# Will this change to a Trainium2 kernel pass its check?

The kernel runs 3 model parts in a row (lintf, moonenc, read2) on the 8 cores of one Trainium2 chip. It is written with Tile and Bass and kept as a source tree under src/, which a build step joins into one file. The check builds it, runs it in the instruction-level simulator with the race detector on, and compares the outputs with a reference. The source before the change passes.

## The change

~~~diff
--- a/src/lintf/merge.py
+++ b/src/lintf/merge.py
@@ -14,10 +14,10 @@
         mm.chain(pe, banks.bank(K.pairs, n)[:96, :], [(K.c.ident1[:], L.xo[:, 512 * n : 512 * n + 512])], stop=False)
 def columns(K):
     pe, act, c = K.pe, K.act, K.c
-    pe.wait_ge(K.vec, 2)
+    pe.wait_ge(K.lm.ac2, mix.AC["turned"][1])
     for n in ("l.b_mup", "m.g_a0", "m.g_m0", "m.g_a1", "m.g_m1"):
         pe.wait_ge(K.ring[N[n] % RING], 16 * (N[n] // RING + 1))
-    up, gains = banks.half(K.pairs, 6)[:, :8], banks.half(K.pairs, 4)[: MC.KP, :16]
+    up, gains = banks.half(K.pairs, 4)[:, :8], banks.half(K.pairs, 7)[: MC.KP, :16]
     vectors.turn(pe, c, up, C.VEC_UP, 1, 512, 4)
     vectors.turn(pe, c, gains, MC.VEC, 4, MC.D, MC.KB).then_inc(K.vec, 1)
     act.wait_ge(K.vec, 3)
--- a/src/lintf/mix.py
+++ b/src/lintf/mix.py
@@ -10,7 +10,7 @@
     pe, act, L, M = K.pe, K.act, K.l, K.lm
     tiles = TURNED_K[g]
     out = banks.half(K.pairs, KTURN[g])
-    pe.wait_ge(M.dv1, DONE[1]["k"] if g else 29)
+    pe.wait_ge(M.dv1, DONE[1]["k"] if g else 32)
     if g:
         pe.wait_ge(M.dv2, 2)
     mm.turn(pe, K.c.ident, [(out[:, n * P : (n + 1) * P], L.kT[:, c * P : (c + 1) * P]) for n, c in enumerate(tiles)]).then_inc(M.pe2, 1)
@@ -21,7 +21,7 @@
     pe, L, M = K.pe, K.l, K.lm
     pe.wait_ge(M.dv1, DONE[g]["q"])
     if g == 0:
-        pe.wait_ge(M.ac1, 22)
+        pe.wait_ge(M.ac1, 19)
     for i in range(3):
         tok = slice((3 * g + i) * P, (3 * g + i + 1) * P)
         for h in range(2):
@@ -42,7 +42,7 @@
     act.wait_ge(K.made, 11)
     pe.wait_ge(M.ac2, AC["k"][g])
     pe.wait_ge(M.ac1, V[g])
-    pe.wait_ge(*((M.ac2, AC["states"][0]) if g else (M.ac1, 24)))
+    pe.wait_ge(*((M.ac2, AC["states"][0]) if g else (M.ac1, 21)))
     acc = banks.bank(K.pairs, 1)
     for s in slots:
         out = acc[:, (s - slots[0]) * 130 : (s - slots[0] + 1) * 130]
--- a/src/lintf/norm1.py
+++ b/src/lintf/norm1.py
@@ -3,6 +3,10 @@
 from src.common.stream import RING
 from src.lintf import config as C
 from src.order import N
+BASE, ROWS = (0, 4, 8, 12, 21, 25), (5, 9, 13, 20, 26, 29)
+def arrived(M, first, j):
+    act, by_act, by_dve = {0: (5, 3, 11), 1: (6, 8, 15), 3: (4, 18, 27)}[first]
+    return (M.ac1, by_act + j) if j < act else (M.dv1, by_dve + j)
 def columns(K):
     pe, act, c = K.pe, K.act, K.c
     for n in ("g_a", "b_a", "g_m", "b_m"):
@@ -20,19 +24,21 @@
     stats(K, 0)
     for i in range(C.TILES):
         mv, mean, var, rstd = L.mv[:, i], L.mv[:, i, 0:1], L.mv[:, i, 1:2], L.rstd[:, i : i + 1]
-        base = 4 * i + (2 if i > 3 else 0)
+        base = BASE[i]
         dve.wait_ge(M.dv1, max(base, 1))
         dve.bn_aggr(mv, L.st[:, i % 2]).then_inc(M.dv1, 1)
         dve.wait_ge(M.dv1, base + 2)
         dve.tensor_scalar(var, var, C.EPS, None, OP.add).then_inc(M.dv1, 1)
         pool.wait_ge(M.dv1, base + 3)
         norm.inverse(pool, rstd, var, K.c.half[:]).then_inc(M.po1, 1)
+        if i == 3:
+            out(K, range(1), dve, range(5, 8))
         if i < 5:
             stats(K, i + 1)
         dve.wait_ge(M.po1, i + 1)
         if i < 2:
             norm.minus(dve, L.nmr[:, i : i + 1], mean, rstd).then_inc(M.dv1, 1)
-            act.wait_ge(M.dv1, 4 * i + 5)
+            act.wait_ge(M.dv1, ROWS[i])
             norm.center_act(act, L.xh[:, i, :], L.x[:, i, :], L.nmr[:, i : i + 1], rstd).then_inc(M.ac1, 1)
         else:
             if i > 2:
@@ -42,17 +48,17 @@
             out(K, range(1, 3), dve, (6, 7))
 def turns(K, i):
     pe, L, M = K.pe, K.l, K.lm
-    pe.wait_ge(M.ac1 if i < 2 else M.dv1, i + 1 if i < 2 else (13, 17, 23, 26)[i - 2])
+    pe.wait_ge(M.ac1 if i < 2 else M.dv1, i + 1 if i < 2 else ROWS[i])
     x = L.xh[:, i % 3, :].rearrange("p (c j) -> p j c", j=8)
     for j in range(8):
         if i == 3 and j % 2 == 0:
-            pe.wait_ge(M.ac1 if j < 6 else M.dv1, 12 + j if j < 6 else 19)
+            pe.wait_ge(*arrived(M, 1, j + 1))
         last = mm.turn(pe, K.c.ident, [(turned(K, j, range(i, i + 1)), x[:, j, :])])
     last.then_inc(M.pe1, 1)
 def turned(K, j, tiles):
     first = tiles[0]
     if first == 0:
-        return banks.half(K.pairs, 7)[:, j * P : (j + 1) * P]
+        return banks.half(K.pairs, 7 - j // 5)[:, (j % 5) * P : (j % 5 + 1) * P]
     at, width = (first - 1, 2) if first < 3 else (first - 3, 3)
     at = ((j % 2) * width + at) * P
     return banks.half(K.pairs, j // 2)[:, at : at + len(tiles) * P]
--- a/src/lintf/program.py
+++ b/src/lintf/program.py
@@ -17,12 +17,9 @@
     norm1.turns(K, 0)
     norm1.columns(K)
     spin(4, 3)
+    norm1.out(K, range(1), K.act, range(5))
     norm1.turns(K, 1)
-    merge.columns(K)
-    spin(5, 2)
     norm1.turns(K, 2)
-    spin(5, 4)
-    norm1.out(K, range(1), K.act, range(8))
     norm1.out(K, range(1, 3), K.act, range(6))
     project.sums(K, 0, "kq")
     project.sums(K, 0, "v")
@@ -69,9 +66,9 @@
     spin(4, 15)
     heads(K, spin)
     fill.window(K, WINDOWS[0])
-    spin(4, 3)
+    merge.columns(K)
     merge.sums(K)
-    spin(4, 10)
+    spin(6, 10)
     merge.normed(K)
     merge.turned(K)
     merge.spread(K)
--- a/src/lintf/project.py
+++ b/src/lintf/project.py
@@ -2,22 +2,23 @@
 from src.common.names import AF, OP, P
 from src.common.stream import RING
 from src.lintf import config as C
+from src.lintf import norm1
 from src.order import N
 BANKS = ({"q": 4, "k": 5, "v": 6}, {"q": 7, "k": 5, "v": 6})
 SUMS = ({"k": 4, "q": 5, "v": 6}, {"k": 10, "q": 11, "v": 12})
-EXP = ({"k": 19, "q": 20}, {"k": 27, "q": 28})
-DONE = ({"k": 27, "q": 32}, {"k": 34, "q": 35})
-V = (25, 29)
+EXP = ({"k": 16, "q": 17}, {"k": 24, "q": 25})
+DONE = ({"k": 30, "q": 35}, {"k": 37, "q": 38})
+V = (22, 26)
 BIAS = {"q": 0, "k": P, "v": 2 * P}
 PARTS = ((range(0, 1), range(1, 3)), (range(3, 6),))
-ORDER = {0: range(8), 1: (0, 1, 2, 3, 6, 4, 7, 5), 3: (4, 0, 5, 1, 6, 2, 7, 3)}
+ORDER = {0: (0, 1, 5, 2, 6, 3, 7, 4), 1: (0, 1, 2, 3, 4, 6, 5, 7), 3: (4, 0, 5, 1, 6, 2, 7, 3)}
 def sums(K, g, names, meanwhile=None):
     pe, L, M = K.pe, K.l, K.lm
     row = slice(C.ROW_QK, C.ROW_QK + 1)
     ones = K.c.ones[row, :].unsqueeze(1).to_broadcast([1, 3, P])
     acc = {s: banks.bank(K.pairs, BANKS[g][s])[:, : C.HALF] for s in names}
     if g == 0:
-        pe.wait_ge(K.vec, 5)
+        pe.wait_ge(K.vec, 2)
         for s in names:
             for n in ("b_" + s, "w" + s):
                 pe.wait_ge(K.ring[N["l." + n] % RING], 16 * (N["l." + n] // RING + 1))
@@ -34,14 +35,8 @@
         for n, j in enumerate(ORDER[first]):
             if n == 4 and meanwhile:
                 meanwhile()
-            if "k" not in names:
-                pass
-            elif first == 0:
-                pe.wait_ge(M.ac1, 3 + j)
-            elif first == 1:
-                pe.wait_ge(M.ac1 if j < 6 else M.dv1, 11 + j if j < 6 else 12 + j)
-            else:
-                pe.wait_ge(M.ac1 if j < 4 else M.dv1, 21 + j if j < 4 else 24 + j)
+            if "k" in names:
+                pe.wait_ge(*norm1.arrived(M, first, j))
             stop = n == 7
             for s in names:
                 w = {"q": L.wq, "k": L.wk, "v": L.wv}[s][:, j, :]
@@ -69,7 +64,7 @@
     for s in "kq":
         e = L.e[:, "qk".index(s), :]
         by_dve = g == 1 and s == "k"
-        act.wait_ge(*((M.dv1, 33) if by_dve else (M.ac1, EXP[g][s] - 2)))
+        act.wait_ge(*((M.dv1, 36) if by_dve else (M.ac1, EXP[g][s] - 2)))
         act.activation(e, e, AF.Exp, scale=1.0 if by_dve else -1.0).then_inc(M.ac1, 1)
 def elu_dve(K, g, s):
     dve, L, M = K.dve, K.l, K.lm
~~~

## Review

The diff moves bank halves, semaphore counts and the place of merge.columns within src/lintf/program.py. In that file, at the hunks at lines 17 to 28 and 69 to 77, in what order do the calls come, and what stands around the moved calls?

~~~text
$ cat -n src/lintf/program.py | sed -n '1,80p'
1	from src.common import banks, exchange, warm
2	from src.common.names import AF
3	from src.lintf import merge, mix, mlp, norm1, project
4	from src.moonenc import program as moonenc
5	from src.moonenc.project import tables
6	from src.read2 import fill
7	from src.read2.config import WINDOWS
8	def start(K):
9	    K.c.make(K.pool, K.made)
10	    K.pool.memset(K.l.va[:], 1.0).then_inc(K.made, 1)
11	    K.pool.memset(K.l.state[:], 0.0).then_inc(K.made, 1)
12	    exchange.credit(K.pool, K.lm.ready, K.lm.out_ready)
13	    K.c.picker(K.nc, K.made)
14	    K.pe.wait_ge(K.made, 3)
15	def heads(K, spin):
16	    norm1.rows(K)
17	    norm1.turns(K, 0)
18	    norm1.columns(K)
19	    spin(4, 3)
20	    norm1.turns(K, 1)
21	    merge.columns(K)
22	    spin(5, 2)
23	    norm1.turns(K, 2)
24	    spin(5, 4)
25	    norm1.out(K, range(1), K.act, range(8))
26	    norm1.out(K, range(1, 3), K.act, range(6))
27	    project.sums(K, 0, "kq")
28	    project.sums(K, 0, "v")
29	    project.elu_act(K, 0)
30	    project.elu_dve(K, 0, "k")
31	    for i in range(3, 6):
32	        norm1.turns(K, i)
33	    spin(7, 3)
34	    norm1.out(K, range(3, 6), K.dve, range(4, 8))
35	    norm1.out(K, range(3, 6), K.act, range(4))
36	    project.v_out(K, 0)
37	    project.elu_dve(K, 0, "q")
38	    def between():
39	        mix.turned_k(K, 0)
40	        mix.scores(K, 0)
41	    project.sums(K, 1, "kq", between)
42	    for h in range(2):
43	        mix.masked(K, 0, h)
44	    project.elu_act(K, 1)
45	    mix.states(K, 0)
46	    project.sums(K, 1, "v")
47	    project.v_out(K, 1)
48	    for s in "kq":
49	        project.elu_dve(K, 1, s)
50	    mix.scores(K, 1)
51	    mix.turned_k(K, 1)
52	    mix.outputs(K, 0)
53	    for h in range(2):
54	        mix.masked(K, 1, h)
55	    mix.states(K, 1)
56	    mix.divided(K, 0)
57	    spin(7, 1)
58	    mix.outputs(K, 1)
59	    mix.divided(K, 1)
60	    mix.turned(K, 0)
61	    merge.residual(K)
62	    spin(5, 2)
63	    mix.turned(K, 1)
64	    mix.send(K)
65	def run(K):
66	    def spin(bank, count):
67	        warm.spin(K.pe, K.c.ident, banks.bank(K.pairs, bank), count)
68	    start(K)
69	    spin(4, 15)
70	    heads(K, spin)
71	    fill.window(K, WINDOWS[0])
72	    spin(4, 3)
73	    merge.sums(K)
74	    spin(4, 10)
75	    merge.normed(K)
76	    merge.turned(K)
77	    merge.spread(K)
78	    merge.in_two(K)
79	    tables(K)
80	    moonenc.prepare(K)
~~~

Lines 15 to 64 give the order of heads, and the diff puts the moved merge.columns in place of spin(4, 3) at line 72, after fill.window at line 71. Hazards to follow: K.vec counts, halves 6 and 7, and the shifted counts of M.ac1 and M.dv1. What do stats, rows, columns, turns and out in src/lintf/norm1.py increment and await?

~~~text
$ cat -n src/lintf/norm1.py | sed -n '1,80p'
1	from src.common import banks, mm, norm, vectors
2	from src.common.names import AF, OP, P
3	from src.common.stream import RING
4	from src.lintf import config as C
5	from src.order import N
6	def columns(K):
7	    pe, act, c = K.pe, K.act, K.c
8	    for n in ("g_a", "b_a", "g_m", "b_m"):
9	        pe.wait_ge(K.ring[N["l." + n] % RING], 16 * (N["l." + n] // RING + 1))
10	    psum = banks.half(K.pairs, 5)
11	    vectors.turn(pe, c, psum, C.VEC, 4, C.D, 8).then_inc(K.vec, 1)
12	    act.wait_ge(K.vec, 1)
13	    vectors.out(act, c.cols[:, :32], psum, 4, 8).then_inc(K.vec, 1)
14	def stats(K, i):
15	    dve, L, M, n = K.dve, K.l, K.lm, N[f"l.x{i}"]
16	    dve.wait_ge(K.ring[n % RING], 16 * (n // RING + 1))
17	    norm.moments(dve, L.st[:, i % 2], L.x[:, i, :], C.D).then_inc(M.dv1, 1)
18	def rows(K):
19	    dve, pool, act, L, M = K.dve, K.pool, K.act, K.l, K.lm
20	    stats(K, 0)
21	    for i in range(C.TILES):
22	        mv, mean, var, rstd = L.mv[:, i], L.mv[:, i, 0:1], L.mv[:, i, 1:2], L.rstd[:, i : i + 1]
23	        base = 4 * i + (2 if i > 3 else 0)
24	        dve.wait_ge(M.dv1, max(base, 1))
25	        dve.bn_aggr(mv, L.st[:, i % 2]).then_inc(M.dv1, 1)
26	        dve.wait_ge(M.dv1, base + 2)
27	        dve.tensor_scalar(var, var, C.EPS, None, OP.add).then_inc(M.dv1, 1)
28	        pool.wait_ge(M.dv1, base + 3)
29	        norm.inverse(pool, rstd, var, K.c.half[:]).then_inc(M.po1, 1)
30	        if i < 5:
31	            stats(K, i + 1)
32	        dve.wait_ge(M.po1, i + 1)
33	        if i < 2:
34	            norm.minus(dve, L.nmr[:, i : i + 1], mean, rstd).then_inc(M.dv1, 1)
35	            act.wait_ge(M.dv1, 4 * i + 5)
36	            norm.center_act(act, L.xh[:, i, :], L.x[:, i, :], L.nmr[:, i : i + 1], rstd).then_inc(M.ac1, 1)
37	        else:
38	            if i > 2:
39	                dve.wait_ge(M.pe1, i - 2)
40	            norm.center(dve, L.xh[:, i % 3, :], L.x[:, i, :], mean, rstd).then_inc(M.dv1, 1)
41	        if i == 3:
42	            out(K, range(1, 3), dve, (6, 7))
43	def turns(K, i):
44	    pe, L, M = K.pe, K.l, K.lm
45	    pe.wait_ge(M.ac1 if i < 2 else M.dv1, i + 1 if i < 2 else (13, 17, 23, 26)[i - 2])
46	    x = L.xh[:, i % 3, :].rearrange("p (c j) -> p j c", j=8)
47	    for j in range(8):
48	        if i == 3 and j % 2 == 0:
49	            pe.wait_ge(M.ac1 if j < 6 else M.dv1, 12 + j if j < 6 else 19)
50	        last = mm.turn(pe, K.c.ident, [(turned(K, j, range(i, i + 1)), x[:, j, :])])
51	    last.then_inc(M.pe1, 1)
52	def turned(K, j, tiles):
53	    first = tiles[0]
54	    if first == 0:
55	        return banks.half(K.pairs, 7)[:, j * P : (j + 1) * P]
56	    at, width = (first - 1, 2) if first < 3 else (first - 3, 3)
57	    at = ((j % 2) * width + at) * P
58	    return banks.half(K.pairs, j // 2)[:, at : at + len(tiles) * P]
59	def out(K, tiles, engine, blocks):
60	    c, L, M = K.c.cols, K.l, K.lm
61	    engine.wait_ge(K.vec, 2)
62	    engine.wait_ge(M.pe1, {0: 1, 1: 3, 3: 9}[tiles[0]])
63	    for j in blocks:
64	        src, at = turned(K, j, tiles), tiles[0] * P
65	        dst, gain, bias = L.hT[:, j, at : at + len(tiles) * P], c[:, C.G_A[j] : C.G_A[j] + 1], c[:, C.B_A[j] : C.B_A[j] + 1]
66	        if engine is K.act:
67	            engine.activation(dst, src, AF.Identity, scale=gain, bias=bias).then_inc(M.ac1, 1)
68	        else:
69	            engine.tensor_scalar(dst, src, gain, bias, OP.mult, OP.add).then_inc(M.dv1, 1)
~~~

The hunk of src/lintf/project.py renumbers EXP, DONE and V and takes the waits on M.ac1 and M.dv1 from norm1.arrived. Which instructions increment those two semaphores in this file, and in which engine order under heads at lines 25 to 49 of program.py?

~~~text
$ cat -n src/lintf/project.py | sed -n '1,80p'
1	from src.common import banks
2	from src.common.names import AF, OP, P
3	from src.common.stream import RING
4	from src.lintf import config as C
5	from src.order import N
6	BANKS = ({"q": 4, "k": 5, "v": 6}, {"q": 7, "k": 5, "v": 6})
7	SUMS = ({"k": 4, "q": 5, "v": 6}, {"k": 10, "q": 11, "v": 12})
8	EXP = ({"k": 19, "q": 20}, {"k": 27, "q": 28})
9	DONE = ({"k": 27, "q": 32}, {"k": 34, "q": 35})
10	V = (25, 29)
11	BIAS = {"q": 0, "k": P, "v": 2 * P}
12	PARTS = ((range(0, 1), range(1, 3)), (range(3, 6),))
13	ORDER = {0: range(8), 1: (0, 1, 2, 3, 6, 4, 7, 5), 3: (4, 0, 5, 1, 6, 2, 7, 3)}
14	def sums(K, g, names, meanwhile=None):
15	    pe, L, M = K.pe, K.l, K.lm
16	    row = slice(C.ROW_QK, C.ROW_QK + 1)
17	    ones = K.c.ones[row, :].unsqueeze(1).to_broadcast([1, 3, P])
18	    acc = {s: banks.bank(K.pairs, BANKS[g][s])[:, : C.HALF] for s in names}
19	    if g == 0:
20	        pe.wait_ge(K.vec, 5)
21	        for s in names:
22	            for n in ("b_" + s, "w" + s):
23	                pe.wait_ge(K.ring[N["l." + n] % RING], 16 * (N["l." + n] // RING + 1))
24	    else:
25	        pe.wait_ge(M.ac1 if "v" in names else M.dv1, V[0] if "v" in names else DONE[0]["k"])
26	    for s in names:
27	        bias = K.c.rows[row, BIAS[s] : BIAS[s] + P]
28	        out = acc[s].rearrange("p (i t) -> p i t", i=3)
29	        left, right = (K.c.ones[row, :], bias.unsqueeze(1).to_broadcast([1, 3, P])) if s == "v" else (bias, ones)
30	        pe.matmul(out, left, right, start=True, stop=False, skip_group_check=True)
31	    for tiles in PARTS[g]:
32	        first = tiles[0]
33	        cols = slice((first % 3) * P, (first % 3 + len(tiles)) * P)
34	        for n, j in enumerate(ORDER[first]):
35	            if n == 4 and meanwhile:
36	                meanwhile()
37	            if "k" not in names:
38	                pass
39	            elif first == 0:
40	                pe.wait_ge(M.ac1, 3 + j)
41	            elif first == 1:
42	                pe.wait_ge(M.ac1 if j < 6 else M.dv1, 11 + j if j < 6 else 12 + j)
43	            else:
44	                pe.wait_ge(M.ac1 if j < 4 else M.dv1, 21 + j if j < 4 else 24 + j)
45	            stop = n == 7
46	            for s in names:
47	                w = {"q": L.wq, "k": L.wk, "v": L.wv}[s][:, j, :]
48	                if s != "v":
49	                    rhs = L.hT[:, j, first * P : (first + len(tiles)) * P]
50	                    last = pe.matmul(acc[s][:, cols], w, rhs, start=False, stop=stop, skip_group_check=True)
51	                else:
52	                    for i in tiles:
53	                        out = acc[s][:, (i % 3) * P : (i % 3 + 1) * P]
54	                        last = pe.matmul(out, L.hT[:, j, i * P : (i + 1) * P], w, start=False, stop=stop, skip_group_check=True)
55	                if stop and tiles is PARTS[g][-1]:
56	                    last.then_inc(M.pe1, 1)
57	def elu_act(K, g):
58	    act, dve, L, M = K.act, K.dve, K.l, K.lm
59	    for s in "kq":
60	        e, src = L.e[:, "qk".index(s), :], banks.bank(K.pairs, BANKS[g][s])[:, : C.HALF]
61	        if g == 1 and s == "k":
62	            dve.wait_ge(M.pe1, SUMS[1]["k"])
63	            dve.tensor_scalar(e, src, 0.0, None, OP.min).then_inc(M.dv1, 1)
64	            continue
65	        act.wait_ge(M.pe1, SUMS[g][s])
66	        if g == 1:
67	            act.wait_ge(M.dv1, DONE[0][s])
68	        act.activation(e, src, AF.Relu, scale=-1.0).then_inc(M.ac1, 1)
69	    for s in "kq":
70	        e = L.e[:, "qk".index(s), :]
71	        by_dve = g == 1 and s == "k"
72	        act.wait_ge(*((M.dv1, 33) if by_dve else (M.ac1, EXP[g][s] - 2)))
73	        act.activation(e, e, AF.Exp, scale=1.0 if by_dve else -1.0).then_inc(M.ac1, 1)
74	def elu_dve(K, g, s):
75	    dve, L, M = K.dve, K.l, K.lm
76	    out = (L.qT if s == "q" else L.kT)[:, g * C.HALF : (g + 1) * C.HALF]
77	    src = banks.bank(K.pairs, BANKS[g][s])[:, : C.HALF]
78	    dve.wait_ge(M.ac1, EXP[g][s])
79	    dve.scalar_tensor_tensor(out, src, 1.0, L.e[:, "qk".index(s), :], OP.add, OP.max).then_inc(M.dv1, 1)
80	def v_out(K, g):
~~~

Counting program order over those lines, dv1 reaches 22 at out of tiles 1 and 2, 29 at rows and 30 at elu k, matching BASE, ROWS and DONE; ac1 gives 3 to 7, 8 to 13, then 14 to 17. Open are K.vec and halves 4 and 7 in merge.columns, from the first hunk. Who writes, increments and reads those in src/lintf/merge.py?

~~~text
$ cat -n src/lintf/merge.py | sed -n '1,80p'
1	from src.common import banks, exchange, mm, norm, vectors
2	from src.common.names import AF, OP
3	from src.common.stream import RING
4	from src.lintf import config as C
5	from src.lintf import mix
6	from src.moonenc import config as MC
7	from src.order import N
8	def residual(K):
9	    pe, L = K.pe, K.l
10	    pe.wait_ge(K.lm.ac2, mix.AC["states"][1])
11	    for n in ("xo", "b_o"):
12	        pe.wait_ge(K.ring[N["l." + n] % RING], 16 * (N["l." + n] // RING + 1))
13	    for n in range(2):
14	        mm.chain(pe, banks.bank(K.pairs, n)[:96, :], [(K.c.ident1[:], L.xo[:, 512 * n : 512 * n + 512])], stop=False)
15	def columns(K):
16	    pe, act, c = K.pe, K.act, K.c
17	    pe.wait_ge(K.vec, 2)
18	    for n in ("l.b_mup", "m.g_a0", "m.g_m0", "m.g_a1", "m.g_m1"):
19	        pe.wait_ge(K.ring[N[n] % RING], 16 * (N[n] // RING + 1))
20	    up, gains = banks.half(K.pairs, 6)[:, :8], banks.half(K.pairs, 4)[: MC.KP, :16]
21	    vectors.turn(pe, c, up, C.VEC_UP, 1, 512, 4)
22	    vectors.turn(pe, c, gains, MC.VEC, 4, MC.D, MC.KB).then_inc(K.vec, 1)
23	    act.wait_ge(K.vec, 3)
24	    vectors.out(act, c.cols[:, C.B_UP : C.B_UP + 4], up, 1, 4).then_inc(K.vec, 1)
25	    vectors.out(act, c.cols[: MC.KP, MC.GAIN : MC.GAIN + 16], gains, 4, MC.KB).then_inc(K.vec, 1)
26	def sums(K):
27	    pe, L, M = K.pe, K.l, K.lm
28	    pe.wait_ge(M.land_mix, 16)
29	    for n in ("wo0", "wo1"):
30	        pe.wait_ge(K.ring[N["l." + n] % RING], 16 * (N["l." + n] // RING + 1))
31	    for n in range(2):
32	        at = slice(512 * n, 512 * n + 512)
33	        mm.chain(pe, banks.bank(K.pairs, n)[:96, :], [(L.mixA[:, r, :], L.wo[:, r, at]) for r in range(8)], start=False).then_inc(M.pe3, 1)
34	def normed(K):
35	    dve, act, pool, L, M = K.dve, K.act, K.pool, K.l, K.lm
36	    half = [banks.bank(K.pairs, n)[:96, :] for n in range(2)]
37	    st, mv, rstd, nmr = L.st[:96, 0], L.mv[:96, 0], L.rstd[:96, 0:1], L.nmr[:96, 0:1]
38	    for n in range(2):
39	        dve.wait_ge(M.pe3, 1 + n)
40	        last = norm.moments(dve, st[:, n : n + 1], half[n], 512)
41	    last.then_inc(M.dv3, 1)
42	    dve.wait_ge(M.dv3, 1)
43	    dve.bn_aggr(mv, st).then_inc(M.dv3, 1)
44	    dve.wait_ge(M.dv3, 2)
45	    dve.tensor_scalar(mv[:, 1:2], mv[:, 1:2], C.EPS, None, OP.add).then_inc(M.dv3, 1)
46	    pool.wait_ge(M.dv3, 3)
47	    norm.inverse(pool, rstd, mv[:, 1:2], K.c.half[:96]).then_inc(M.po3, 1)
48	    dve.wait_ge(M.po3, 1)
49	    norm.minus(dve, nmr, mv[:, 0:1], rstd).then_inc(M.dv3, 1)
50	    norm.center(dve, L.xh2[:, :512], half[0], mv[:, 0:1], rstd).then_inc(M.dv3, 1)
51	    act.wait_ge(M.dv3, 4)
52	    norm.center_act(act, L.xh2[:, 512:], half[1], nmr, rstd).then_inc(M.ac3, 1)
53	def turned(K):
54	    pe, act, dve, L, M, c = K.pe, K.act, K.dve, K.l, K.lm, K.c.cols
55	    pe.wait_ge(M.dv3, 5)
56	    pe.wait_ge(M.ac3, 1)
57	    x = L.xh2[:].rearrange("p (c j) -> p j c", j=8)
58	    for n, blocks in enumerate((range(5), range(5, 8))):
59	        out = banks.half(K.pairs, 2 + n)
60	        mm.turn(pe, K.c.ident, [(out[:, (j % 5) * 96 : (j % 5 + 1) * 96], x[:, j, :]) for j in blocks]).then_inc(M.pe3, 1)
61	    dve.wait_ge(M.pe3, 3)
62	    act.wait_ge(M.pe3, 4)
63	    for j in range(8):
64	        src = banks.half(K.pairs, 2 + j // 5)[:, (j % 5) * 96 : (j % 5 + 1) * 96].rearrange("p (i r) -> p i r", r=16)
65	        gain, bias = c[:, C.G_M[j] : C.G_M[j] + 1], c[:, C.B_M[j] : C.B_M[j] + 1]
66	        if j < 5:
67	            dve.tensor_scalar(L.h2[:, :, j, :], src, gain, bias, OP.mult, OP.add).then_inc(M.dv3, 1)
68	        else:
69	            act.activation(L.h2[:, :, j, :], src, AF.Identity, scale=gain, bias=bias).then_inc(M.ac3, 1)
70	    act.wait_ge(M.dv3, 5)
71	    for n in range(2):
72	        act.activation(L.x2[:, 512 * n : 512 * n + 512], banks.bank(K.pairs, n)[:96, :], AF.Copy).then_inc(M.ac3, 1)
73	def in_two(K):
74	    pool, L, M = K.pool, K.l, K.lm
75	    hi, lo = L.x2s
76	    x = L.x2[:, : C.NEXT]
77	    pool.wait_ge(M.ac3, 6)
78	    pool.tensor_copy(hi[:], x).then_inc(M.two, 1)
79	    pool.wait_ge(M.two, 1)
80	    pool.tensor_tensor(lo[:], x, hi[:], OP.subtract).then_inc(M.two, 1)
~~~

Lines 15 to 25 of merge.py show PE turning into two halves and adding one, then Activation adding two. The old wait on K.vec at 5 in sums is lowered to 2, so later readers of cols need cover. Where over the whole of src/ is vec awaited or raised, and where are halves, B_UP, GAIN, merge.columns and fill.window used?

~~~text
$ grep -rnE '\.vec\b|B_UP|GAIN|banks\.half|def half|merge\.columns|fill\.window|VEC_UP|banks\.bank\(K\.pairs, [4-7]' src
src/schedule.py:24:    K.made, K.vec, K.end, K.end2, K.gone, K.gone2 = (tc.alloc_semaphore(n) for n in ("made", "vec", "end", "end2", "gone", "gone2"))
src/common/banks.py:6:def half(pairs, k):
src/common/consts.py:13:        self.vec = z.put("vec", [P, 1024], BF)
src/common/vectors.py:3:    src = c.vec[at : at + n, :width].rearrange("v (p j) -> v j p", j=blocks)
src/moonenc/config.py:7:GAIN, VEC = 32, 32
src/moonenc/mlp.py:31:        out = banks.half(K.pairs, 6 * n)
src/moonenc/mlp.py:34:        src, dst = banks.half(K.pairs, 6 * n)[: C.KP, : 2 * C.OWN], M.mT[:, 2 * n : 2 * n + 2, :].rearrange("p b t -> p (b t)")
src/moonenc/mlp.py:52:    normed.turned(K, M.hM, C.GAIN + 2 * l + 1, 1, T.peC, T.acC, T.dvC, pe0 + 3, ac0 + 2, dv0 + 1)
src/moonenc/mlp.py:57:    warm.spin(pe, K.c.ident, banks.bank(K.pairs, 6), 2)
src/moonenc/mlp.py:60:        acc = banks.bank(K.pairs, 4 + g)
src/moonenc/project.py:11:    pool.tensor_scalar(c.turn[:, 0], c.turn_raw[:], C.SCALE, None, OP.mult).then_inc(M.vec, 1)
src/moonenc/project.py:12:    pool.tensor_copy(c.turn[:, 1], c.turn_raw[:]).then_inc(M.vec, 1)
src/moonenc/project.py:16:    pool.wait_ge(K.mm.vec, 2)
src/moonenc/project.py:39:    v = banks.bank(K.pairs, 4)[: C.OWN, : C.D].rearrange("p (h e) -> p h e", e=C.E)
src/moonenc/normed.py:35:        bank = banks.half(K.pairs, 2 * pair + n)
src/moonenc/normed.py:39:        bank = banks.half(K.pairs, 2 * pair + n)
src/moonenc/loads.py:15:            out[f"m.{n}{l}"] = c.vec[row : row + 1, : C.D], ins[n][l : l + 1, :]
src/moonenc/attend.py:8:    k0, k1, q0, q1 = (banks.half(K.pairs, n)[:52] for n in (4, 5, 7, 6))
src/moonenc/attend.py:48:    out = banks.half(K.pairs, 4 + i % 2)
src/moonenc/attend.py:52:    T, src, dst = K.mm, banks.half(K.pairs, 4 + i % 2)[:, :768], K.m.pT[:, i % 2].rearrange("p t q -> p (t q)")
src/moonenc/attend.py:68:    out = banks.bank(K.pairs, 6)[:, i * 52 : (i + 1) * 52]
src/moonenc/attend.py:76:    out = banks.bank(K.pairs, 6)[:, :312].rearrange("p (i e) -> p i e", e=52)
src/moonenc/attend.py:82:        warm.spin(K.pe, K.c.ident, banks.bank(K.pairs, 7), count)
src/moonenc/program.py:10:    K.pool.memset(K.m.hM[96:, 3, :], 1.0).then_inc(K.mm.vec, 1)
src/moonenc/program.py:12:        K.pool.wait_ge(K.mm.vec, 3 + n)
src/moonenc/program.py:13:        K.pool.memset(t[:], 0.0).then_inc(K.mm.vec, 1)
src/moonenc/program.py:20:    K.pool.sem_inc(T.vec, 1)
src/moonenc/program.py:22:        e.wait_ge(T.vec, 6)
src/moonenc/program.py:38:        normed.turned(K, M.hT, C.GAIN + 2 * l, 0, T.peA, T.acA, T.dvA, l * C.PE_A, l * C.AC_A, l * C.DV_A, rows=3)
src/moonenc/program.py:52:            fill.window(K, WINDOWS[4])
src/moonenc/program.py:58:            fill.window(K, WINDOWS[2])
src/read2/readout.py:7:    a, b = (banks.half(K.pairs, n) for n in (2, 3))
src/read2/readout.py:57:    out = banks.half(K.pairs, 4 + g % 2)
src/read2/mlp.py:40:    turned = [banks.half(K.pairs, n)[: C.KP, :384] for n in range(2)]
src/read2/mlp.py:63:    out = banks.half(K.pairs, 3)[: C.KP, :256]
src/read2/mlp.py:73:        acc = banks.bank(K.pairs, 4 + n)[:, : C.HALF]
src/read2/fill.py:11:    K.pool.sem_inc(K.mm.vec, 1)
src/read2/fill.py:13:        e.wait_ge(K.mm.vec, 7)
src/read2/fill.py:23:        out = banks.half(K.pairs, C.FILL[u][0])
src/read2/fill.py:35:        src = banks.half(K.pairs, C.FILL[u][0])
(72 lines in all)
~~~

The first 40 of 72 lines did not show every user of vec, but point to src/read2/fill.py lines 23 and 35, where a half is picked through C.FILL; line 71 of program.py runs that window ahead of the moved turns. Which halves does the window fill and who drains them, in what order and behind which semaphores?

~~~text
$ cat -n src/read2/fill.py | sed -n '1,60p'
1	from src.common import banks, gaps, mm
2	from src.common.names import AF, P
3	from src.common.stream import RING
4	from src.read2 import config as C
5	from src.order import N
6	def wait_all(K, engine, units):
7	    engine.wait_ge(K.rm.fd, gaps.count(C.FILL, units, "dve"))
8	    engine.wait_ge(K.rm.fa, gaps.count(C.FILL, units, "act"))
9	def free(K):
10	    K.pool.wait_ge(K.lm.out_b, 16 * 2)
11	    K.pool.sem_inc(K.mm.vec, 1)
12	    for e in (K.act, K.dve):
13	        e.wait_ge(K.mm.vec, 7)
14	def turns(K, units):
15	    pe, R = K.pe, K.r
16	    for u in units:
17	        g, b = C.UNITS[u]
18	        for w in gaps.before(C.FILL, u):
19	            by = C.FILL[w][1]
20	            pe.wait_ge(K.rm.fd if by == "dve" else K.rm.fa, gaps.count(C.FILL, w + 1, by))
21	        load = N[f"r.tab{g}"]
22	        pe.wait_ge(K.ring[load % RING], 16 * (load // RING + 1))
23	        out = banks.half(K.pairs, C.FILL[u][0])
24	        if b < 4:
25	            pairs = [(out[:, t * P : (t + 1) * P], R.tab[:, g * C.TILES + t, b * P : (b + 1) * P]) for t in range(C.TILES)]
26	        else:
27	            pairs = [(out[64 * (t // 4) : 64 * (t // 4) + 64, (t % 4) * P : (t % 4 + 1) * P], R.tab[:, g * C.TILES + t, 512:]) for t in range(C.TILES)]
28	        mm.turn(pe, K.c.ident, pairs).then_inc(K.rm.fp, 1)
29	def out(K, units, engine):
30	    R = K.r
31	    for u in units:
32	        if C.FILL[u][1] != engine:
33	            continue
34	        g, b = C.UNITS[u]
35	        src = banks.half(K.pairs, C.FILL[u][0])
36	        dst, src = (R.tabT[:, C.SLOT[g], b, :], src) if b < 4 else (R.tab4[:, g, :], src[:, :512])
37	        if engine == "dve":
38	            K.dve.wait_ge(K.rm.fp, u + 1)
39	            K.dve.tensor_copy(dst, src).then_inc(K.rm.fd, 1)
40	        else:
41	            K.act.wait_ge(K.rm.fp, u + 1)
42	            K.act.activation(dst, src, AF.Copy).then_inc(K.rm.fa, 1)
43	def window(K, units):
44	    turns(K, units)
45	    out(K, units, "act")
46	    out(K, units, "dve")
~~~

Lines 14 to 42 of fill.py turn each unit into half C.FILL[u][0] on PE, and its named engine copies it out behind rm.fp, raising rm.fd or rm.fa; merge.columns at lines 17 to 22 awaits neither. Does the first window in src/read2/config.py, imported as C, hold half 4 or 7, and which engine drains it?

~~~text
$ cat -n src/read2/config.py | sed -n '1,40p'
1	D, WIDE, EXTRA, HID, OWN, EPS = 576, 416, 160, 192, 16, 1e-6
2	KB, KP = 6, 96
3	GROUPS, TILES = 6, 8
4	HALF = 288
5	SLOT = (2, 1, 3, 0, 4, 5)
6	_WINDOWS = (
7	    ((5, "act"), (6, "dve"), (5, "act"), (6, "dve")),
8	    ((5, "act"), (6, "dve"), (5, "act")),
9	    ((2, "dve"),),
10	    ((5, "act"), (6, "act")),
11	    ((5, "act"), (7, "act"), (6, "act"), (5, "dve"), (7, "dve")),
12	    ((7, "act"), (0, "dve")),
13	    ((5, "act"), (7, "act"), (6, "act"), (4, "dve"), (5, "dve"), (7, "dve")),
14	    ((6, "act"), (7, "dve"), (3, "act")),
15	    ((6, "act"), (7, "act"), (4, "dve"), (5, "dve")),
16	)
17	_BLOCKS = [(g, b) for g in range(6) for b in range(4)]
18	UNITS = _BLOCKS[:12] + [(0, 4), (1, 4), (2, 4)] + _BLOCKS[12:16] + [(3, 4)] + _BLOCKS[16:20] + [(4, 4)] + _BLOCKS[20:] + [(5, 4)]
19	FILL = sum(_WINDOWS, ())
20	_ENDS = [sum(map(len, _WINDOWS[: n + 1])) for n in range(len(_WINDOWS))]
21	WINDOWS = [range(end - len(w), end) for w, end in zip(_WINDOWS, _ENDS)]
~~~

The first window, lines 6 to 8 and 21 of src/read2/config.py, uses halves 5, 6, 5, 6; its last unit is drained by dve from half 6, while the changed line in program.py spins on bank 6 after merge.sums. Does src/common/banks.py make half 6 and bank 6 the same bytes?

~~~text
$ grep -rnE '^(def|    ?[a-z].*)' src/common/banks.py
2:def place(nc):
3:    return [nc.alloc_psum_tensor(f"pair{k}", [P, 2, 512], F32) for k in range(4)]
4:def bank(pairs, k):
5:    return pairs[k // 2][:, k % 2, :]
6:def half(pairs, k):
7:    return pairs[k // 2][:, k % 2, :].bitcast(BF)
~~~

Lines 57 and 67 in the printed sources call warm.spin, imported from src/common, with a bank and a count. Which columns of the bank does that helper write, and does it await any semaphore that would order it after the copy out of half 6?

~~~text
$ grep -rnE '^(def|    ?[a-z].*|.*wait.*)' src/common/warm.py
2:def spin(pe, ident, bank, count):
3:    out = bank.rearrange("p (n c) -> p n c", c=P)
4:    rhs = ident[:].unsqueeze(1).to_broadcast([P, 4, P])
5:    for _ in range(count):
~~~

In banks.py bank and half give one slice in two types, so unit 3 and spin(6, 10) share bytes; lines 2 to 5 of the helper show a full-bank view and no wait line. PE does await M.land_mix in merge.sums and mix.AC turned in the new columns. Do turned and send in mix.py make either imply the DVE copy out?

~~~text
$ cat -n src/lintf/mix.py | sed -n '1,80p'
1	from src.common import banks, exchange, mm
2	from src.common.names import AF, OP, P
3	from src.lintf.project import DONE, V
4	PE = {"k": (1, 7), "scores": (2, 5), "states": (4, 9), "out": (8, 10), "turned": (11, 12)}
5	AC = {"k": (1, 4), "states": (3, 6), "turned": (7, 8)}
6	TURNED_K = (range(3), range(3, 5))
7	SLOTS = (range(3), range(3, 5))
8	KTURN, SCORES, OUT, TURNED = (2, 0), ((3, 0), (4, 5)), (2, 6), (3, 7)
9	def turned_k(K, g):
10	    pe, act, L, M = K.pe, K.act, K.l, K.lm
11	    tiles = TURNED_K[g]
12	    out = banks.half(K.pairs, KTURN[g])
13	    pe.wait_ge(M.dv1, DONE[1]["k"] if g else 29)
14	    if g:
15	        pe.wait_ge(M.dv2, 2)
16	    mm.turn(pe, K.c.ident, [(out[:, n * P : (n + 1) * P], L.kT[:, c * P : (c + 1) * P]) for n, c in enumerate(tiles)]).then_inc(M.pe2, 1)
17	    act.wait_ge(M.pe2, PE["k"][g])
18	    dst = L.ktok[:, tiles[0] : tiles[-1] + 1, :].rearrange("p c e -> p (c e)")
19	    act.activation(dst, out[:, : len(tiles) * P], AF.Copy).then_inc(M.ac2, 1)
20	def scores(K, g):
21	    pe, L, M = K.pe, K.l, K.lm
22	    pe.wait_ge(M.dv1, DONE[g]["q"])
23	    if g == 0:
24	        pe.wait_ge(M.ac1, 22)
25	    for i in range(3):
26	        tok = slice((3 * g + i) * P, (3 * g + i + 1) * P)
27	        for h in range(2):
28	            rows = slice(64 * h, 64 * h + 64)
29	            out = banks.bank(K.pairs, SCORES[g][h])[:, i * P : (i + 1) * P]
30	            m = pe.matmul(out, L.kT[rows, tok], L.qT[rows, tok], start=True, stop=True, skip_group_check=True)
31	            if i == 2:
32	                m.then_inc(M.pe2, 1)
33	def masked(K, g, h):
34	    dve, L, M = K.dve, K.l, K.lm
35	    dve.wait_ge(M.pe2, PE["scores"][g] + h)
36	    src = banks.bank(K.pairs, SCORES[g][h])[:, : 3 * P].rearrange("p (i t) -> p i t", t=P)
37	    mask = K.c.mask[:].unsqueeze(1).to_broadcast([P, 3, P])
38	    dve.tensor_tensor(L.A[:, h, 3 * g : 3 * g + 3, :], src, mask, OP.mult).then_inc(M.dv2, 1)
39	def states(K, g):
40	    pe, act, L, M = K.pe, K.act, K.l, K.lm
41	    slots = SLOTS[g]
42	    act.wait_ge(K.made, 11)
43	    pe.wait_ge(M.ac2, AC["k"][g])
44	    pe.wait_ge(M.ac1, V[g])
45	    pe.wait_ge(*((M.ac2, AC["states"][0]) if g else (M.ac1, 24)))
46	    acc = banks.bank(K.pairs, 1)
47	    for s in slots:
48	        out = acc[:, (s - slots[0]) * 130 : (s - slots[0] + 1) * 130]
49	        last = mm.chain(pe, out, [(L.ktok[:, c, :], L.va[:, c].rearrange("p h e -> p (h e)")) for c in range(s + 1)])
50	    last.then_inc(M.pe2, 1)
51	    act.wait_ge(M.pe2, PE["states"][g])
52	    src = acc[:, : len(slots) * 130].rearrange("p (s e) -> p s e", e=130)
53	    for h in range(2):
54	        rows, cols = slice(64 * h, 64 * h + 64), slice(65 * h, 65 * h + 65)
55	        act.activation(L.state[rows, slots[0] : slots[-1] + 1, cols], src[rows, :, cols], AF.Copy).then_inc(M.ac2, 1)
56	def outputs(K, g):
57	    pe, L, M = K.pe, K.l, K.lm
58	    pe.wait_ge(M.dv2, 2 * g + 2)
59	    pe.wait_ge(M.ac1, V[g])
60	    for i in range(3 * g, 3 * g + 3):
61	        tok = slice(i * P, (i + 1) * P)
62	        out = banks.bank(K.pairs, OUT[g])[:, (i % 3) * 130 : (i % 3 + 1) * 130]
63	        for h in range(2):
64	            last = mm.chain(pe, out[:, 65 * h : 65 * h + 65], [(L.A[:, h, i, :], L.va[:, i, h, :])], start=h == 0, stop=i == 0)
65	        if i in (1, 4):
66	            pe.wait_ge(M.ac2, AC["states"][g])
67	        if i:
68	            last = mm.chain(pe, out, [(L.qT[:, tok], L.state[:, i - 1, :])], start=False)
69	    last.then_inc(M.pe2, 1)
70	def divided(K, g):
71	    dve, L, M = K.dve, K.l, K.lm
72	    dve.wait_ge(M.pe2, PE["out"][g])
73	    tiles = slice(3 * g, 3 * g + 3)
74	    out = banks.bank(K.pairs, OUT[g])[:, :390].rearrange("p (i h e) -> p i h e", i=3, h=2)
75	    den = L.den[:, tiles, :]
76	    dve.tensor_scalar(den, out[:, :, :, 64], 1e-6, None, OP.add).then_inc(M.dv2, 1)
77	    dve.wait_ge(M.dv2, 3 * g + 5)
78	    dve.reciprocal(den, den).then_inc(M.dv2, 1)
79	    dve.wait_ge(M.dv2, 3 * g + 6)
80	    mix = L.mix[:, tiles, :].rearrange("p i (h e) -> p i h e", h=2)
~~~

Lines 5 to 80 of mix.py show AC turned as counts of ac2 and the PE waits of scores, states and turned_k that the diff shifts to 19, 21 and 32; send and turned lie past line 80. They decide whether land_mix, awaited in merge.sums, can follow the copy of unit 3. Which engine and semaphores release the send, and who reads halves 3 and 7 in turned?

~~~text
$ cat -n src/lintf/mix.py | sed -n '80,125p'
80	    mix = L.mix[:, tiles, :].rearrange("p i (h e) -> p i h e", h=2)
81	    dve.tensor_tensor(mix, out[:, :, :, 0:64], den.unsqueeze(3).to_broadcast([P, 3, 2, 64]), OP.mult).then_inc(M.dv2, 1)
82	def turned(K, g):
83	    pe, act, L, M = K.pe, K.act, K.l, K.lm
84	    pe.wait_ge(M.dv2, 3 * g + 7)
85	    out = banks.half(K.pairs, TURNED[g])
86	    mm.turn(pe, K.c.ident, [(out[:, n * P : (n + 1) * P], L.mix[:, 3 * g + n, :]) for n in range(3)]).then_inc(M.pe2, 1)
87	    act.wait_ge(M.pe2, PE["turned"][g])
88	    dst = L.mixT[:, :, 3 * g : 3 * g + 3, :].rearrange("p s i r -> p i s r")
89	    act.activation(dst, out[:, : 3 * P].rearrange("p (i s r) -> p i s r", i=3, r=16), AF.Copy).then_inc(M.ac2, 1)
90	def send(K):
91	    pool, L, M = K.pool, K.l, K.lm
92	    pool.wait_ge(M.ready, 16)
93	    pool.wait_ge(M.ac2, AC["turned"][1])
94	    exchange.scatter(pool, L.mixA[:], L.mixT[:].rearrange("p s i r -> p s (i r)"), M.land_mix, M.out_mix, "R p S f -> S p R f")
~~~

Lines 92 and 93 of mix.py show Pool releasing the send on ready and ac2, and line 89 Activation draining halves 3 and 7 ahead of it, so land_mix carries no count of rm.fd. Still to settle is what spin does on bank 6: does the loop begun at line 5 of src/common/warm.py write PSUM on PE without any wait?

~~~text
$ cat -n src/common/warm.py | sed -n '1,12p'
1	from src.common.names import P
2	def spin(pe, ident, bank, count):
3	    out = bank.rearrange("p (n c) -> p n c", c=P)
4	    rhs = ident[:].unsqueeze(1).to_broadcast([P, 4, P])
5	    for _ in range(count):
6	        pe.matmul(out, ident[:], rhs, start=True, stop=True)
~~~

Line 6 of warm.py is a PE matmul into the bank with start=True, and no line of that file is a wait. So spin(6, 10) writes bank 6 while unit 3 of the first window may still be read there by DVE. Later readers of B_UP and GAIN after the delayed merge.columns were not read and stay open. Does the check report the conflict on bank 6?

## Verdict

1. The change drains tile 0 on two engines, renumbers M.ac1 and M.dv1, and moves merge.columns behind fill.window, with spin(4, 10) becoming spin(6, 10).
2. Counts: in norm1.rows, dv1 gives 16 to 18 for tile 0, 21 and 22 for tiles 1 and 2, and 29 at the end of rows. Elu k is 30, tiles 3 to 5 take 31 to 34, elu q 35. ac1 gives 3 to 7, 8 to 13, 14 to 17, 18 to 21, then V at 22. BASE, ROWS, arrived, EXP, DONE and the waits in mix.py agree.
3. Tile 0 in halves 7 and 6: PE awaits each block in the kq sums before v writes bank 6. K.vec at 2 covers the read of half 5.
4. merge.columns in halves 4 and 7: ac2 at turned covers the Activation read of half 7; masked on half 4 is behind dv2, which mix.outputs(1) awaits on PE. The first window uses halves 5 and 6.
5. Later readers of the columns B_UP and GAIN were not opened; this stays open.
6. Heaviest risk: unit 3 of that window is (6, dve), copied by DVE behind rm.fp and raising rm.fd. banks.py puts half 6 and bank 6 on the same bytes. PE then runs merge.columns and merge.sums, awaiting vectors, ac2, weights and land_mix. The send awaits ready and ac2. None of these carries that copy. warm.spin has no wait, so its write to bank 6 is unordered with the DVE read. The old spin used bank 4. This should fire as a data race.

Forecast: data race.

## The check

~~~text
tile_stack_lintf_moonenc_read2.py: 41 modules, 1858 lines
E   concourse.bass_interp.WorkerRaceCondition: Worker process crashed during simulation: 1 (exit code 1), 2 (exit code 1), 3 (exit code 1), 4 (exit code 1), 5 (exit code 1), 6 (exit code 1), 7 (exit code 1), 8 (exit code 1)
E   Worker 1 raised bass_rust.PsumBankConflict: PSUM bank conflict (core 0): PE WRITE(pair3) and the earlier DVE READ(pair3) both use PSUM bank 6, partitions 0-31, and nothing orders them: the earlier instruction is DVE instruction #57 and engine PE is only synchronized with DVE instructions through #56. Two engines may not access one 2048-byte PSUM bank within the same 32-partition quadrant at the same time, reads included and whether or not their bytes overlap (here partitions 0-127 on DVE and 0-127 on PE): the bank is one single-ported RAM per partition and the hardware does not arbitrate. On trn2 the NEFF runs to completion and NRT reports TRAINIUM_NC_ERROR_TYPE_PSUM_COLLISION (NRT_EXEC_COMPLETED_WITH_ERR, code 1004), a colliding read can return corrupted data and a colliding Activation or DVE write is mostly dropped; measured for every pairing of a PE write, an Activation read or write and a DVE read or write in one block, clean across quadrants and across banks. Order the two with a semaphore wait, or put them on different banks. (neuron-cc's scheduler fences such pairs, in a p
E   Prior Instruction I-899 : DVE TensorCopy wait:S[r_fp]>=4 out=[dt.bfloat16@timed_kernel/r_tabT_183_set+11264:[[24576, 128], [1, 1024]]] in=[dt.bfloat16@pair3_set:[[2048, 128], [1, 1024]]]  update:S[r_fd]++1 layer=timed_kernel
E   Current Instruction I-936 :  PE Matmult out=[dt.float32@pair3_set:[[1024, 128], [1, 512]]] in=[dt.bfloat16@timed_kernel/c_ident_94_set:[[128, 128], [0, 4], [1, 128]], dt.bfloat16@timed_kernel/c_ident_94_set:[[128, 128], [1, 128]]] start_tensor_calc=True stop_tensor_calc=True tile_size=(128, 128) tile_position=(0, 0)  layer=timed_kernel
E   Prior READ AP: PhysicalAccessPattern(ap=[[2048, 128], [1, 1024]], offset=0, dtype=dt.bfloat16, dynamic_ap_info=None, memref='pair3', memsetref='pair3_set', shape_register=None, bass_ap=None)
E   Current WRITE AP: PhysicalAccessPattern(ap=[[1024, 128], [1, 512]], offset=0, dtype=dt.float32, dynamic_ap_info=None, memref='pair3', memsetref='pair3_set', shape_register=None, bass_ap=None)
E   Prior Instruction Traceback:
E     File "test_sim_stack_lintf_moonenc_read2.py", line 1161, in test_tile_stack_lintf_moonenc_read2
E       _rtest()
E     File "test_sim_stack_lintf_moonenc_read2.py", line 867, in test_tile_stack_lintf_moonenc_read2
E       _ret = tile_stack_lintf_moonenc_read2_kernel(tc, ins, outs)
E     File "src/main.py:12, in tile_stack_lintf_moonenc_read2_kernel
E       schedule__run(tc, ins, outs)
E     File "src/schedule.py:63, in schedule__run
E       lintf_program__run(K)
E     File "src/lintf/program.py:68, in lintf_program__run
E       read2_fill__window(K, read2_config__WINDOWS[0])
E     File "src/read2/fill.py:46, in read2_fill__window
E       read2_fill__out(K, units, "dve")
E     File "src/read2/fill.py:39, in read2_fill__out
E       K.dve.tensor_copy(dst, src).then_inc(K.rm.fd, 1)
E   Current Instruction Traceback:
E     File "test_sim_stack_lintf_moonenc_read2.py", line 1161, in test_tile_stack_lintf_moonenc_read2
E       _rtest()
E     File "test_sim_stack_lintf_moonenc_read2.py", line 867, in test_tile_stack_lintf_moonenc_read2
E       _ret = tile_stack_lintf_moonenc_read2_kernel(tc, ins, outs)
E     File "src/main.py:12, in tile_stack_lintf_moonenc_read2_kernel
E       schedule__run(tc, ins, outs)
E     File "src/schedule.py:63, in schedule__run
E       lintf_program__run(K)
E     File "src/lintf/program.py:71, in lintf_program__run
E       spin(6, 10)
E     File "src/lintf/program.py:64, in spin
E       common_warm__spin(K.pe, K.c.ident, common_banks__bank(K.pairs, bank), count)
E     File "src/common/warm.py:6, in common_warm__spin
E       pe.matmul(out, ident[:], rhs, start=True, stop=True)
E   (The other workers' errors are in this exception's `raised`, and on stderr.)
1 failed
~~~

## Finding the cause

The message confirms the conflict: spin(6, 10) against the copy of unit 3 by DVE at fill.py line 39, with PE one DVE instruction short. Bank 2 is a candidate, since mix.turned(0) awaits dv2 at 7 before it. What follows merge.turned in program.py, and could the delayed columns in halves 4 and 7 meet it?

~~~text
$ cat -n src/lintf/program.py | sed -n '60,120p'
60	    mix.turned(K, 1)
61	    mix.send(K)
62	def run(K):
63	    def spin(bank, count):
64	        warm.spin(K.pe, K.c.ident, banks.bank(K.pairs, bank), count)
65	    start(K)
66	    spin(4, 15)
67	    heads(K, spin)
68	    fill.window(K, WINDOWS[0])
69	    merge.columns(K)
70	    merge.sums(K)
71	    spin(6, 10)
72	    merge.normed(K)
73	    merge.turned(K)
74	    merge.spread(K)
75	    merge.in_two(K)
76	    tables(K)
77	    moonenc.prepare(K)
78	    K.act.preload_act_table(AF.Gelu_apprx_tanh)
79	    spin(4, 12)
80	    fill.wait_all(K, K.pe, WINDOWS[0].stop)
81	    mlp.up(K, 0)
82	    mlp.up(K, 1)
83	    for i in (0, 1):
84	        mlp.down(K, i)
85	    mlp.send(K, 0)
86	    mlp.up(K, 2)
87	    mlp.up(K, 3)
88	    for i in (2, 3):
89	        mlp.down(K, i)
90	    mlp.send(K, 1)
91	    for i in (4, 5):
92	        mlp.down(K, i)
93	        mlp.send(K, i - 2)
94	    K.act.preload_act_table(AF.Exp)
95	    mlp.bias(K)
96	    mlp.total(K, 0)
97	    fill.window(K, WINDOWS[1])
98	    for p in (1, 2, 3):
99	        mlp.total(K, p)
~~~

Line 80 of program.py shows PE awaiting all of the first window before mlp.up, and line 79 spins on bank 4 after merge.turned, which awaits ac3 at 1, past the Activation reads of columns. Still open is who reads B_UP in src/lintf/mlp.py. Which engine does it, and behind which waits?

~~~text
$ cat -n src/lintf/mlp.py | sed -n '1,60p'
1	from src.common import banks, exchange, mm
2	from src.common.names import AF, OP, P
3	from src.common.stream import RING
4	from src.lintf import config as C
5	from src.order import N
6	DOWN = (7, 0, 1)
7	def up(K, p):
8	    pe, act, L, M, c = K.pe, K.act, K.l, K.lm, K.c.cols
9	    i, n = C.PIECES[p]
10	    if p == 0:
11	        for load in (N["l.wu0"], N["l.wu1"]):
12	            pe.wait_ge(K.ring[load % RING], 16 * (load // RING + 1))
13	    pe.wait_ge(getattr(M, f"land_h{p}"), 16)
14	    rows = L.h2A[:, 1024 * i : 1024 * (i + n)].rearrange("p (s i j r) -> p j i s r", s=8, i=n, j=8)
15	    for g in (2 * p, 2 * p + 1):
16	        if g >= 3:
17	            pe.wait_ge(M.hid, 2 * (g - 3) + 2)
18	        acc = banks.bank(K.pairs, 4 + g % 3)
19	        for k in range(2):
20	            m = 2 * (g % 2) + k
21	            out = acc[:, k * n * P : (k + 1) * n * P].rearrange("p (i s r) -> p i s r", i=n, r=16)
22	            last = mm.chain(pe, out, [(L.wu[:, j, :].rearrange("p (c m) -> p m c", m=4)[:, m, :], rows[:, j]) for j in range(8)])
23	        last.then_inc(M.up, 1)
24	        act.wait_ge(K.vec, 5)
25	        act.wait_ge(M.up, g + 1)
26	        for k in range(2):
27	            m = 2 * (g % 2) + k
28	            src = acc[:, k * n * P : (k + 1) * n * P]
29	            act.activation(L.hid[:, m, i * P : (i + n) * P], src, AF.Gelu_apprx_tanh, bias=c[:, C.B_UP + m : C.B_UP + m + 1]).then_inc(M.hid, 1)
30	def down(K, i):
31	    pe, act, dve, L, M = K.pe, K.act, K.dve, K.l, K.lm
32	    if i == 0:
33	        pe.wait_ge(K.ring[N["l.wd"] % RING], 16 * (N["l.wd"] // RING + 1))
34	    pe.wait_ge(M.hid, 4 * sum(first <= i for first, _ in C.PIECES))
35	    if i in (1, 2):
36	        pe.wait_ge(M.ac3, 4 + i)
37	    if i >= 3:
38	        pe.wait_ge(M.pd if i % 2 else M.pa, (i - 3) // 2 + 1)
39	    acc = banks.bank(K.pairs, DOWN[i % 3])[:, : C.NEXT]
40	    mm.chain(pe, acc, [(L.hid[:, m, i * P : (i + 1) * P], L.wd[:, m, : C.NEXT]) for m in range(4)]).then_inc(M.dn, 1)
41	    if i % 2 == 0:
42	        dve.wait_ge(M.dn, i + 1)
43	        dve.tensor_copy(L.part[:, i, : C.NEXT], acc).then_inc(M.pd, 1)
44	    else:
45	        act.wait_ge(M.dn, i + 1)
46	        act.activation(L.part[:, i, : C.NEXT], acc, AF.Copy).then_inc(M.pa, 1)
47	def send(K, p):
48	    pool, L, M = K.pool, K.l, K.lm
49	    i, n = C.SENDS[p]
50	    pool.wait_ge(M.pd, (i + n + 1) // 2)
51	    pool.wait_ge(M.pa, (i + n) // 2)
52	    dst, src = L.got[:, i : i + n, : C.NEXT], L.part[:, i : i + n, : C.NEXT]
53	    exchange.scatter(pool, dst, src, getattr(M, f"land_p{p}"), M.out_p, "R (S r) i c -> S (R r) i c", r=16)
54	def bias(K):
55	    pe, M, c = K.pe, K.lm, K.c
56	    pe.wait_ge(K.ring[N["l.b_mdown"] % RING], 16 * (N["l.b_mdown"] // RING + 1))
57	    pe.wait_ge(M.dv3, 10)
58	    pe.wait_ge(M.ac3, 4)
59	    row = slice(C.ROW_D, C.ROW_D + 1)
60	    pe.wait_ge(M.two, 2)
~~~

The GAIN columns are written by Activation in merge.columns, now later than before, and the earlier grep pointed to src/moonenc/normed.py lines 35 and 39 for the turned that takes C.GAIN. Which engines read those columns there, and do they await a count raised after merge.columns?

~~~text
$ cat -n src/moonenc/normed.py | sed -n '1,60p'
1	from src.common import banks, mm, norm
2	from src.common.names import AF, OP
3	from src.moonenc import config as C
4	def rows(K, x, dv, po, po0, dv0, ready):
5	    dve, pool, M = K.dve, K.pool, K.m
6	    var = M.mv[:, 1:2]
7	    dve.wait_ge(dv, dv0 + 1)
8	    dve.bn_aggr(M.mv[:], M.st[:]).then_inc(dv, 1)
9	    dve.wait_ge(dv, dv0 + 2)
10	    dve.tensor_scalar(var, var, C.EPS, None, OP.add).then_inc(dv, 1)
11	    pool.wait_ge(dv, dv0 + 3)
12	    norm.inverse(pool, M.rstd[:], var, K.c.half[: C.OWN]).then_inc(po, 1)
13	    dve.wait_ge(*ready)
14	    dve.wait_ge(po, po0 + 1)
15	    norm.center(dve, M.xh[:], x, M.mv[:, 0:1], M.rstd[:]).then_inc(dv, 1)
16	def centered(K, x, dv, po, dv0, moved=None):
17	    dve, pool, M = K.dve, K.pool, K.m
18	    mean, var = M.mv[:, 0:1], M.mv[:, 1:2]
19	    norm.moments(dve, M.st, x, C.D).then_inc(dv, 1)
20	    dve.wait_ge(dv, dv0 + 1)
21	    dve.bn_aggr(M.mv[:], M.st[:]).then_inc(dv, 1)
22	    dve.wait_ge(dv, dv0 + 2)
23	    if moved:
24	        moved(dv, dv0 + 1)
25	        dve.wait_ge(K.lm.y, 1)
26	        x = M.x0
27	    dve.tensor_scalar(M.xh[:], x, mean, None, OP.subtract).then_inc(dv, 1)
28	    dve.tensor_scalar(var, var, C.EPS, None, OP.add).then_inc(dv, 1)
29	    pool.wait_ge(dv, dv0 + 4)
30	    norm.inverse(pool, M.rstd[:], var, K.c.half[: C.OWN]).then_inc(po, 1)
31	def turned(K, out, gain, pair, pe, ac, dv, pe0, ac0, dv0, rows=4):
32	    x = K.m.xh[:].rearrange("p (c b) -> p b c", b=4)
33	    K.pe.wait_ge(dv, dv0 + rows)
34	    for n in range(2):
35	        bank = banks.half(K.pairs, 2 * pair + n)
36	        pairs = [(bank[: C.KP, b * C.OWN : (b + 1) * C.OWN], x[:, 2 * n + b, :]) for b in range(2)]
37	        mm.turn(K.pe, K.c.ident, pairs).then_inc(pe, 1)
38	    for n, engine, mark in ((0, K.dve, dv), (1, K.act, ac)):
39	        bank = banks.half(K.pairs, 2 * pair + n)
40	        engine.wait_ge(pe, pe0 + n + 1)
41	        for b in range(2):
42	            src, dst = bank[: C.KP, b * C.OWN : (b + 1) * C.OWN], out[: C.KP, 2 * n + b, :]
43	            at = gain + 4 * (2 * n + b)
44	            g = K.c.cols[: C.KP, at : at + 1]
45	            if n == 0:
46	                K.dve.tensor_scalar(dst, src, g, None, OP.mult).then_inc(mark, 1)
47	            else:
48	                K.act.activation(dst, src, AF.Copy, scale=g).then_inc(mark, 1)
49	ORDER = (0, 2, 1, 3)
50	def wait_block(K, b, ac, dv, ac0, dv0):
51	    K.pe.wait_ge(dv if b < 2 else ac, dv0 + 5 + b if b < 2 else ac0 + b - 1)
~~~

The spin after merge.sums must lie on a bank with no reader left unordered, and merge.turned uses halves 2 and 3 after it. What does spread, past line 80 of merge.py, write or await, and does any of it touch bank 2 between the sums and merge.turned?

~~~text
$ cat -n src/lintf/merge.py | sed -n '72,110p'
72	        act.activation(L.x2[:, 512 * n : 512 * n + 512], banks.bank(K.pairs, n)[:96, :], AF.Copy).then_inc(M.ac3, 1)
73	def in_two(K):
74	    pool, L, M = K.pool, K.l, K.lm
75	    hi, lo = L.x2s
76	    x = L.x2[:, : C.NEXT]
77	    pool.wait_ge(M.ac3, 6)
78	    pool.tensor_copy(hi[:], x).then_inc(M.two, 1)
79	    pool.wait_ge(M.two, 1)
80	    pool.tensor_tensor(lo[:], x, hi[:], OP.subtract).then_inc(M.two, 1)
81	def spread(K):
82	    pool, L, M = K.pool, K.l, K.lm
83	    pool.wait_ge(M.dv3, 10)
84	    pool.wait_ge(M.ac3, 4)
85	    for p, (i, n) in enumerate(C.PIECES):
86	        dst = L.h2A[:, 1024 * i : 1024 * (i + n)].rearrange("p (s f) -> p s f", s=8)
87	        src = L.h2[:, i : i + n].rearrange("p i j r -> p (i j r)")
88	        exchange.gather(pool, dst, src, getattr(M, f"land_h{p}"), M.out_h, "R p f -> S p R f")
~~~

Lines 81 to 88 of merge.py issue no bank access; mlp.py line 24 awaits K.vec at 5 on Activation, and PE reaches mlp after ac3, past the reads of columns. Bank 2 is idle there: divided(0) ends dv2 at 7, which mix.turned(0) awaits on PE, and merge.turned writes it later. Does a spin on bank 2 pass?

The message names PE writing pair3, bank 6, with the earlier DVE read of bank 6 unordered: fill.py line 39, waiting r_fp at 4, against spin at program.py line 71. The first window, config.py line 7, gives its fourth unit half 6 and dve. PE turns it and raises rm.fp; DVE copies it and raises rm.fd. PE then awaits ac2, vector loads, weights and land_mix in merge.columns and merge.sums, none carrying that last rm.fd, and line 71 writes bank 6. The change turned spin(4, 10) into spin(6, 10), likely to keep clear of half 4, where columns now puts the upper bias. PE awaits rm.fd and rm.fa for the window at line 80, too late for line 71.

~~~diff
--- a/src/lintf/program.py
+++ b/src/lintf/program.py
@@ -68,7 +68,7 @@
     fill.window(K, WINDOWS[0])
     merge.columns(K)
     merge.sums(K)
-    spin(6, 10)
+    spin(2, 10)
     merge.normed(K)
     merge.turned(K)
     merge.spread(K)
~~~

The check will likely pass. Bank 2 was last read by DVE in mix.divided(0), which ends with dv2 at 7, awaited by PE in mix.turned(0); its next writer is merge.turned on PE. Readers of the merge.columns results lie behind Activation's wait on K.vec at 5 or PE waits.

~~~text
tile_stack_lintf_moonenc_read2.py: 41 modules, 1858 lines
Relative error of output 0 in the simulator: 3.094e-03
Relative error of output 1 in the simulator: 3.562e-03
Relative error of output 2 in the simulator: 9.062e-03
1 passed
~~~

## Why

In src/lintf/program.py the change turned spin(4, 10), issued after merge.sums, into spin(6, 10). The first window in src/read2/config.py gives its fourth unit half 6 and dve; by src/common/banks.py half 6 and bank 6 are the same bytes of pair3. DVE copies that unit out at src/read2/fill.py line 39 and raises rm.fd, and PE awaits that count at fill.wait_all, after the spin. The failing run named this copy and the spin's matmul in a PsumBankConflict; with spin(2, 10) as the one edit the check passed, which isolates the spin's bank.

In these runs this spin failed on bank 6, where PE had not awaited the last DVE copy, and held on bank 4 before the change and on bank 2 after the fix, whose earlier readers PE had awaited.

Read before the verdict: src/lintf/program.py:1-80, src/lintf/norm1.py:1-80, src/lintf/project.py:1-80, src/lintf/merge.py:1-80, src/read2/fill.py:1-60, src/read2/config.py:1-40, src/lintf/mix.py:1-80, src/lintf/mix.py:80-125, src/common/warm.py:1-12.
